# Will this change to a Trainium2 kernel pass its check?

The kernel runs 3 model parts in a row (eva02, sana, gemma270) on the 8 cores of one Trainium2 chip. It is written with Tile and Bass and kept as a source tree under src/, which a build step joins into one file. The check builds it, runs it in the instruction-level simulator with the race detector on, and compares the outputs with a reference. The source before the change passes.

## The change

~~~diff
--- a/src/common/exchange.py
+++ b/src/common/exchange.py
@@ -22,8 +22,19 @@
         for _, route in self._arms():
             self._send(name, out, in_, route(1))
         self.cc.wait_inc(self.sem[name], PAIR_INC, acquire=[out])
+    def to_first(self, name, slot, in_):
+        for rank, route in self._arms():
+            if rank:
+                self._send(name, slot(rank), in_, route(rank))
+    def on_first(self, name, out):
+        for rank, route in self._arms():
+            if rank == 0:
+                core = route.__defaults__[1]
+                total = sum(bin(get_cc_xor_peer_info(core + r, r).peer_dma_mask).count("1") for r in range(1, 8))
+                self.cc.wait_inc(self.sem[name], total, acquire=[out])
+                yield core
 def buffers(t):
     return [t[n][:] for n in ("all_a", "all_b", "own", "h2T_par", "stat_par", "part_in", "every", "h2T_s_par", "part_s_in", "x_in", "x2_all", "parts")]
-def opened(tc, t):
-    return tc.collective(replica_groups=GROUPS, shared_outs=buffers(t), sems=len(NAMES))
+def opened(tc, t, rows):
+    return tc.collective(replica_groups=GROUPS, shared_outs=buffers(t) + [r[:, :] for r in rows], sems=len(NAMES))
 
--- /dev/null
+++ b/src/common/outputs.py
@@ -0,0 +1,13 @@
+from src.common.ops import BF16
+class Gathered:
+    def __init__(self, env, name, tile, width, out):
+        self.env, self.name, self.tile, self.width, self.out = env, name, tile, width, out
+        self.rows = env.nc.dram_tensor(name + "_rows", [1024, width], BF16)
+    def send(self, ex):
+        ex.to_first(self.name, lambda rank: self.rows[rank * 128:rank * 128 + 128, :], self.tile[:, 0:self.width])
+    def store(self, ex):
+        nc = self.env.nc
+        for _ in ex.on_first(self.name, self.rows[:, :]):
+            nc.gpsimd.dma_start(out=self.out[0:128, :], in_=self.tile[:, 0:self.width])
+            nc.gpsimd.dma_start(out=self.out[128:1024, :], in_=self.rows[128:1024, :])
+
--- a/src/common/stream.py
+++ b/src/common/stream.py
@@ -53,7 +53,12 @@
         self.pump(s)
     def settle(self):
         self.credit = {n: (None, 0) for n in self.credit}
-def rows(src, k, cols=None):
+def by_rows(src, k0, k1, pick=lambda v: v, cols=None, step=1):
     src = src[:, :] if cols is None else src[:, cols]
-    return src.rearrange("(k p) c -> p k c", k=k)
+    out = []
+    for k in range(k0, k1, step):
+        n = min(step, k1 - k)
+        part = src[k * 128:(k + n) * 128, :].rearrange("(k p) c -> p k c", k=n)
+        out.append((lambda v, a=k - k0, b=k - k0 + n: pick(v)[:, a:b], part))
+    return out
 
--- a/src/eva02/attention.py
+++ b/src/eva02/attention.py
@@ -42,15 +42,22 @@
     s.pe.wait(*pr.turned[Q, 1])
     mx.prepare(0)
     mix.open(0, mx.read[0] + mx.read[1])
+    warm(7, 3)
     rows = mx.rows(0, 6)
     warm(7, 4)
-    end = mix.chunk(0, 2, rows + [pr.read["val", 1]], between=lambda r: mx.unit(4 + r // 2, r % 2, 3))
+    s.pe.wait(*pr.read["val", 1])
+    def between(r):
+        mx.unit(4 + r // 2, r % 2, 3)
+        if r < 2:
+            warm(4, 2)
+    end = mix.chunk(0, 2, rows, between)
     mx.prepare(1)
     mix.open(1, [])
+    warm(7, 3)
     rows = mx.rows(1, 6)
     warm(7, 4)
     mix.divide(0, 2, end, on_act=False)
-    end = mix.chunk(1, 3, rows)
+    end = mix.chunk(1, 3, rows, between=lambda r: warm(7, 2) if r < 2 else None)
     for i in range(2):
         s.hold(*mix.s_read[i][0], env.arena.pairs[i])
     mix.divide(1, 3, end, on_act=True)
--- a/src/eva02/gate.py
+++ b/src/eva02/gate.py
@@ -1,65 +1,37 @@
 from src.common.ops import FN, MULT
-OWN = {(i, j): (4, 5, 6, 7, 2, 3)[2 * j + i] for i in range(2) for j in range(3)}
-PAR = {(i, j): (0, 1, 4, 5, 6, 7)[2 * j + i] for i in range(2) for j in range(3)}
-class Gate:
-    def __init__(self, env, s, t):
-        self.env, self.s, self.t, self.nc, self.ar = env, s, t, env.nc, env.arena
-        self.silu, self.hid, self.read, self.n = {}, {}, {}, 0
-    def _open(self, banks, i, j):
-        for w in self.read.get(banks[i, j], []):
-            self.s.pe.wait(*w)
-        key, cols = ("e_b_gate", "e_b_up")[i], slice(j * 448, j * 448 + 448)
-        self.env.rows.open(self.env.consts.ones, self.ar.bank(banks[i, j])[:, 0:448], key, cols)
-    def _product(self, banks, src, k, i, j):
-        w = self.loads[k][1][:, i, j * 448:j * 448 + 448]
-        v = self.nc.tensor.matmul(self.ar.bank(banks[i, j])[:, 0:448], src[:, k, :], w, start=False, stop=k == 7)
-        return self.s.pe.sig(v) if k == 7 else v
-    def chunk(self, tile, banks, j, done):
-        nc, s, t, n = self.nc, self.s, self.t, self.n
-        self.n += 1
-        gate, up = banks[0, j], banks[1, j]
+ORDER = (((0, 0), 2), ((0, 1), 3), ((1, 0), 0), ((1, 1), 1), ((0, 2), 2), ((1, 2), 3))
+def run(env, s, t):
+    nc, ar, c = env.nc, env.arena, env.consts
+    loads, silu, hid, read, last = {}, {}, {}, {}, {}
+    for n, ((tile, j), pair) in enumerate(ORDER):
+        src, banks, done = t[("h2T", "h2T_par")[tile]], (2 * pair, 2 * pair + 1), []
+        if j not in loads:
+            loads[j] = [env.stream.take(s) for _ in range(2)]
+        for w in read.get(pair, []):
+            s.pe.wait(*w)
+        for i in range(2):
+            env.rows.open(c.ones, ar.bank(banks[i])[:, 0:448], ("e_b_gate", "e_b_up")[i], slice(j * 448, j * 448 + 448))
+        for i in range(2):
+            for k in range(8):
+                v = nc.tensor.matmul(ar.bank(banks[i])[:, 0:448], src[:, k, :], loads[j][i][1][:, k, :], start=False, stop=k == 7)
+            done.append(s.pe.sig(v))
+            if tile:
+                env.stream.give(s, loads[j][i][0], done[i])
         out = t["hid"][:, tile, j * 448:j * 448 + 448]
         s.act.wait(s.pe, done[0])
         if n > 2:
-            s.act.wait(s.dve, self.hid[n - 3])
-        self.silu[n] = s.act.sig(nc.scalar.activation(out=t["silu"][:, n % 3], in_=self.ar.bank(gate)[:, 0:448], func=FN.Silu))
+            s.act.wait(s.dve, hid[n - 3])
+        silu[n] = s.act.sig(nc.scalar.activation(out=t["silu"][:, n % 3], in_=ar.bank(banks[0])[:, 0:448], func=FN.Silu))
         s.dve.wait(s.pe, done[1])
-        s.dve.wait(s.act, self.silu[n])
-        self.hid[n] = s.dve.sig(nc.vector.tensor_tensor(out=out, in0=self.ar.bank(up)[:, 0:448], in1=t["silu"][:, n % 3], op=MULT))
-        s.dve.wait(s.dve, self.hid[n])
-        self.last = s.dve.sig(nc.vector.bn_stats(out=t["stat"][:, tile, 6 * j:6 * j + 6], in_=out))
-        self.read[gate], self.read[up] = [(s.act, self.silu[n])], [(s.dve, self.hid[n])]
-    def own(self):
-        done = {}
-        self.loads = [None] * 8
-        for i, j in OWN:
-            self._open(OWN, i, j)
-        for k in range(8):
-            self.loads[k] = self.env.stream.take(self.s)
-            for j in range(3):
-                for i in range(2):
-                    done[i, j] = self._product(OWN, self.t["h2T"], k, i, j)
-        for j in range(3):
-            self.chunk(0, OWN, j, (done[0, j], done[1, j]))
-    def partner(self):
-        for j in range(3):
-            done = []
-            for i in range(2):
-                self._open(PAR, i, j)
-                for k in range(8):
-                    p = self._product(PAR, self.t["h2T_par"], k, i, j)
-                done.append(p)
-            self.chunk(1, PAR, j, done)
-        for n, _ in self.loads:
-            self.env.stream.give(self.s, n, p)
-def run(env, s, t):
-    gate, s0 = Gate(env, s, t), env.arena.pairs
-    gate.own()
-    gate.partner()
-    s.hold(s.dve, gate.last, t["stat"], t["hid"])
-    for pair, banks in ((0, (0, 1)), (1, (2, 3)), (2, (4, 5)), (3, (6, 7))):
-        for b in banks:
-            s.hold(*gate.read[b][0], s0[pair])
-    env.nc.scalar.preload_act_table_set("abs_reciprocal_sqrt_and_small")
-    s.uses(t["h2T"], t["h2T_par"], t["silu"], env.consts.half, env.rows.tile)
+        s.dve.wait(s.act, silu[n])
+        hid[n] = s.dve.sig(nc.vector.tensor_tensor(out=out, in0=ar.bank(banks[1])[:, 0:448], in1=t["silu"][:, n % 3], op=MULT))
+        s.dve.wait(s.dve, hid[n])
+        stat = s.dve.sig(nc.vector.bn_stats(out=t["stat"][:, tile, 6 * j:6 * j + 6], in_=out))
+        read[pair] = last[pair] = [(s.act, silu[n]), (s.dve, hid[n])]
+    for pair, readers in last.items():
+        for r in readers:
+            s.hold(*r, ar.pairs[pair])
+    s.hold(s.dve, stat, t["stat"], t["hid"])
+    nc.scalar.preload_act_table_set("abs_reciprocal_sqrt_and_small")
+    s.uses(t["h2T"], t["h2T_par"], t["silu"], c.half, env.rows.tile)
 
--- a/src/eva02/loads.py
+++ b/src/eva02/loads.py
@@ -1,12 +1,13 @@
-from src.common.stream import Load, rows
+from src.common.stream import Load, by_rows
 def loads(g):
-    out = [Load((3, 8, 128), [(lambda v, i=i: v[:, i], rows(g(n), 8)) for i, n in enumerate(("w_q", "w_k", "w_v"))])]
-    for k0, n in ((0, 3), (3, 3), (6, 2)):
-        out.append(Load((n, 1024), [(lambda v: v, rows(g("w_o")[k0 * 128:(k0 + n) * 128, :], n))]))
-    for k in range(8):
-        out.append(Load((2, 1344), [(lambda v, i=i: v[:, i], g(n)[k * 128:k * 128 + 128, :]) for i, n in enumerate(("w_gate", "w_up"))]))
+    qkv = [part for i, n in enumerate(("w_q", "w_k", "w_v")) for part in by_rows(g(n), 0, 8, lambda v, i=i: v[:, i], step=8)]
+    out = [Load((3, 8, 128), qkv)]
+    for a, b in ((0, 3), (3, 6), (6, 8)):
+        out.append(Load((b - a, 1024), by_rows(g("w_o"), a, b)))
+    for j in range(3):
+        out += [Load((8, 448), by_rows(g(n), 0, 8, cols=slice(j * 448, j * 448 + 448), step=2)) for n in ("w_gate", "w_up")]
     for u in range(3):
-        out.append(Load((3, 1024), [(lambda v: v, rows(g("w_down")[u * 384:(u + 1) * 384, :], 3))]))
+        out.append(Load((3, 1024), by_rows(g("w_down"), 3 * u, 3 * u + 3)))
     w = g("w_down")
     out.append(Load((2, 1024), [(lambda v: v[:, 0], w[1152:1280, :]), (lambda v: v[0:64, 1], w[1280:1344, :])]))
     return out
--- a/src/gemma270/layer.py
+++ b/src/gemma270/layer.py
@@ -1,7 +1,7 @@
 from src.gemma270 import attend, leave, mlp, project
-def run(env, t, ex, out):
-    pairs, section = env.arena.pairs, env.lanes.section
-    with section("g_attention") as s:
+def attention_section(env, t, ex):
+    pairs = env.arena.pairs
+    with env.lanes.section("g_attention") as s:
         h = project.first_norm(env, s, t)
         sq = project.products(env, s, t, h)
         ready = project.turned(env, s, t, sq)
@@ -15,6 +15,8 @@
         s.uses(*(t[x] for x in names.split()), env.vec_a.cols, env.consts.half, env.consts.small, *pairs)
     ex.gather("x2", t["x2_all"][:], t["x2_g"][:].rearrange("p k b -> p (k b)"))
     env.stream.settle()
+def mlp_sections(env, t, ex, out):
+    pairs, section = env.arena.pairs, env.lanes.section
     with section("g_mlp") as s:
         n = mlp.norm(env, s, t)
         mlp.down(env, s, t, mlp.gate_up(env, s, t, n))
--- a/src/gemma270/loads.py
+++ b/src/gemma270/loads.py
@@ -1,13 +1,13 @@
-from src.common.stream import Load, rows
+from src.common.stream import Load, by_rows
 KEY_TILES = ((0, 0, 9), (0, 9, 17), (1, 0, 9), (1, 9, 17))
 def keys(g, i):
     b, t0, t1 = KEY_TILES[i]
     return [Load((t1 - t0, 256), [(lambda v: v, g("k_past")[b, 0].rearrange("(p t) e -> p t e", p=128)[:, t0:t1, :])])]
 def weights(g):
-    out = [Load((3, 1024), [(lambda v: v, rows(g("w_q")[0:384, :], 3))]), Load((2, 1024), [(lambda v: v, rows(g("w_q")[384:640, :], 2))])]
-    out.append(Load((2, 5, 256), [(lambda v, i=i: v[:, i], rows(g(n), 5)) for i, n in enumerate(("w_k", "w_v"))]))
-    out += [Load((n, 640), [(lambda v: v, rows(g("w_o")[k * 128:(k + n) * 128, :], n))]) for k, n in ((0, 5), (5, 3))]
-    out.append(Load((2, 5, 256), [(lambda v, i=i: v[:, i], rows(g(n), 5)) for i, n in enumerate(("w_gate", "w_up"))]))
-    out.append(Load((2, 640), [(lambda v: v, rows(g("w_down"), 2))]))
+    out = [Load((n, 1024), by_rows(g("w_q"), k, k + n)) for k, n in ((0, 3), (3, 2))]
+    out.append(Load((2, 5, 256), [x for i, n in enumerate(("w_k", "w_v")) for x in by_rows(g(n), 0, 5, lambda v, i=i: v[:, i], step=5)]))
+    out += [Load((n, 640), by_rows(g("w_o"), k, k + n, step=2)) for k, n in ((0, 5), (5, 3))]
+    out.append(Load((2, 5, 256), [x for i, n in enumerate(("w_gate", "w_up")) for x in by_rows(g(n), 0, 5, lambda v, i=i: v[:, i], step=5)]))
+    out.append(Load((2, 640), by_rows(g("w_down"), 0, 2, step=2)))
     return out
 
--- a/src/sana/layer.py
+++ b/src/sana/layer.py
@@ -17,16 +17,18 @@
     s.hold(*x3, t["x3"])
     s.uses(*(t[n] for n in ("xh_s", "hT_s", "every", "qT", "bd", "mix_s", "mixT", "rden", "y")))
     s.uses(env.consts.half, env.vec_b.cols, env.rows.tile, *env.arena.pairs)
-def run(env, t, ex, loads):
-    section, nc = env.lanes.section, env.nc
-    with section("s_enter") as s:
+def enter_section(env, t, ex, loads):
+    with env.lanes.section("s_enter") as s:
         enter.run(env, s, t, hidden.down_own(env, s, t, loads))
     ex.gather("states", t["every"][:], t["state"][:])
     env.stream.settle()
-    with section("s_attention") as s:
+def attention_section(env, t, ex):
+    with env.lanes.section("s_attention") as s:
         attention(env, s, t)
     ex.to_partner("h2_s", t["h2T_s_par"][:], t["h2T_s"][:])
     env.stream.settle()
+def mlp_sections(env, t, ex):
+    section, nc = env.lanes.section, env.nc
     with section("s_up") as s:
         nc.scalar.preload_act_table_set("gelu_apprx_tanh_and_others")
         up, down = [], []
--- a/src/sana/loads.py
+++ b/src/sana/loads.py
@@ -1,13 +1,13 @@
-from src.common.stream import Load, rows
-def three(w, k0, n=3):
-    return Load((n, 1152), [(lambda v: v, rows(w[k0 * 128:(k0 + n) * 128, :], n))])
+from src.common.stream import Load, by_rows
+def three(w, u):
+    return Load((3, 1152), by_rows(w, 3 * u, 3 * u + 3))
 def loads(g):
-    out = [three(g(n), 3 * u) for n in ("w_k", "w_v", "w_q", "w_o") for u in range(3)]
+    out = [three(g(n), u) for n in ("w_k", "w_v", "w_q", "w_o") for u in range(3)]
     for k in range(0, 9, 2):
         n = min(2, 9 - k)
-        out.append(Load((n, 1440), [(lambda v: v, rows(g("w_mup")[k * 128:(k + n) * 128, :], n))]))
-    out += [three(g("w_mdown"), 3 * u) for u in range(3)]
+        out.append(Load((n, 1440), by_rows(g("w_mup"), k, k + n)))
+    out += [three(g("w_mdown"), u) for u in range(3)]
     w = g("w_mdown")
-    out.append(Load((3, 1152), [(lambda v: v[:, 0:2], rows(w[1152:1408, :], 2)), (lambda v: v[0:32, 2], w[1408:1440, :])]))
+    out.append(Load((3, 1152), by_rows(w, 9, 11) + [(lambda v: v[0:32, 2], w[1408:1440, :])]))
     return out
 
--- a/src/schedule.py
+++ b/src/schedule.py
@@ -1,5 +1,5 @@
 from src.common import exchange
-from src.common.ops import BF16, GROUPS
+from src.common.outputs import Gathered
 from src.eva02 import layer as eva02_layer
 from src.eva02 import loads as eva02_loads
 from src.eva02 import plan as eva02_plan
@@ -12,9 +12,9 @@
 def add_loads(env):
     e, s, g = (lambda n: env.ins["eva02_" + n]), (lambda n: env.ins["sana_" + n]), (lambda n: env.ins["gemma270_" + n])
     eva, sana, st = eva02_loads.loads(e), sana_loads.loads(s), env.stream
-    st.add(eva[:12])
+    st.add(eva[:10])
     st.add(gemma_loads.keys(g, 0))
-    st.add(eva[12:])
+    st.add(eva[10:])
     st.add(gemma_loads.keys(g, 1))
     st.add(sana[:9])
     st.add(gemma_loads.keys(g, 2))
@@ -25,17 +25,16 @@
 def run(env, outs):
     add_loads(env)
     t = env.arena.place_all(eva02_plan.PLAN | sana_plan.PLAN | gemma_plan.plan())
-    with exchange.opened(env.tc, t) as cc:
+    y0, y1 = (Gathered(env, f"y{i}", t[n], w, outs[i]) for i, (n, w) in enumerate((("y", 1024), ("y1", 1152))))
+    with exchange.opened(env.tc, t, [y0.rows, y1.rows]) as cc:
         ex = exchange.Exchange(env.tc, cc)
-        loads = eva02_layer.run(env, t, ex)
-        sana_layer.run(env, t, ex, loads)
-        gemma_layer.run(env, t, ex, outs[2])
-    store(env, t, outs)
-def store(env, t, outs):
-    for name, src, out, width in (("y0_all", "y", outs[0], 1024), ("y1_all", "y1", outs[1], 1152)):
-        rows = env.nc.dram_tensor(name, [1024, width], BF16)
-        with env.tc.collective(replica_groups=GROUPS, shared_outs=[rows[:, :]], sems=1) as cc:
-            inc = cc.remote_dma_broadcast_einops(rows[:, :].rearrange("(r p) f -> r p f", p=128), t[src][:, 0:width], remote_sem=cc.sems[0], repeat="R p f -> S R p f")
-            cc.wait_inc(cc.sems[0], inc, acquire=[rows[:, :]])
-        env.nc.sync.dma_start(out=out[:, :], in_=rows[:, :])
+        sana_layer.enter_section(env, t, ex, eva02_layer.run(env, t, ex))
+        y0.send(ex)
+        sana_layer.attention_section(env, t, ex)
+        y0.store(ex)
+        sana_layer.mlp_sections(env, t, ex)
+        y1.send(ex)
+        gemma_layer.attention_section(env, t, ex)
+        y1.store(ex)
+        gemma_layer.mlp_sections(env, t, ex, outs[2])
 
~~~

## Review

The diff adds warm(7, 3), warm(4, 2) and warm(7, 2) to src/eva02/attention.py and moves the wait on pr.read["val", 1] ahead of mix.chunk. This look asks what warm is in that file, which banks its arguments name, and what stands around the hunk at line 42.

~~~text
$ cat -n src/eva02/attention.py | sed -n '1,75p'
1	from src.common.warm import spin
2	from src.eva02.mixing import Mixing
3	from src.eva02.project import K, Q, V, Projections
4	from src.eva02.scores import Maxima
5	from src.gemma270 import cache
6	def run(env, s, t):
7	    pr, mx, mix = Projections(env, s, t), Maxima(env, s, t), Mixing(env, s, t)
8	    warm = lambda bank, n: spin(env.nc, s, env.arena, bank, env.consts.ident, t["raw"][:, K, 0:512], n, [])
9	    for u in ((K, 0), (K, 1), (Q, 0)):
10	        pr.matmuls(u, range(4))
11	    for u in ((K, 0), (K, 1), (Q, 0)):
12	        pr.finish(u, range(4, 8))
13	    pr.turn((K, 0))
14	    pr.turn((K, 1))
15	    env.stream.pump(s, 14, after=(s.pe, pr.last))
16	    pr.matmuls((V, 0), range(4))
17	    pr.turn((Q, 0))
18	    pr.finish((V, 0), range(4, 8))
19	    pr.matmuls((Q, 1), range(4))
20	    for u in ((K, 0), (K, 1), (Q, 0)):
21	        s.pe.wait(*pr.turned[u])
22	    mx.unit(0, 0, 0, [pr.read[K, 1]])
23	    mx.unit(0, 1, 1, [pr.read[V, 0], pr.read[Q, 0]])
24	    pr.finish((Q, 1), range(4, 8))
25	    mx.unit(1, 0, 0)
26	    pr.matmuls((V, 1), range(4))
27	    pr.turn((Q, 1), on_pool=True)
28	    mx.unit(1, 1, 1)
29	    pr.finish((V, 1), range(4, 8))
30	    env.stream.give(s, pr.load, pr.last)
31	    cache.load_values(env, s, t, s.pe, pr.last)
32	    mx.unit(2, 0, 0)
33	    pr.values(0, 6, pr.free[6])
34	    mx.unit(2, 1, 1)
35	    pr.values(1, 4, [pr.read[V, 1], pr.read[Q, 1]])
36	    s.pe.wait(*pr.free[7][0])
37	    mx.unit(3, 0, 0)
38	    warm(7, 3)
39	    mx.unit(3, 1, 1)
40	    warm(7, 4)
41	    mx.read[3] = [pr.read["val", 0]]
42	    s.pe.wait(*pr.turned[Q, 1])
43	    mx.prepare(0)
44	    mix.open(0, mx.read[0] + mx.read[1])
45	    rows = mx.rows(0, 6)
46	    warm(7, 4)
47	    end = mix.chunk(0, 2, rows + [pr.read["val", 1]], between=lambda r: mx.unit(4 + r // 2, r % 2, 3))
48	    mx.prepare(1)
49	    mix.open(1, [])
50	    rows = mx.rows(1, 6)
51	    warm(7, 4)
52	    mix.divide(0, 2, end, on_act=False)
53	    end = mix.chunk(1, 3, rows)
54	    for i in range(2):
55	        s.hold(*mix.s_read[i][0], env.arena.pairs[i])
56	    mix.divide(1, 3, end, on_act=True)
57	    names = ("all_a", "all_b", "raw", "trig", "turn_a", "turn_b", "qk", "val", "probs", "m_row", "max_part", "max_neg", "max_t", "recip", "mix")
58	    s.uses(*(t[n] for n in names), env.consts.half, env.vec_a.cols)
~~~

Line 8 shows warm as spin from src/common/warm.py, given a bank, t["raw"] and an empty last argument. The new spins go to banks 7 and 4 around mx.rows and mix.chunk. This look asks what spin writes in the bank and whether it waits on earlier readers of it.

~~~text
$ cat -n src/common/warm.py | sed -n '1,20p'
1	def spin(nc, s, arena, bank, lhsT, rhs, n, ready):
2	    for w in ready:
3	        s.pe.wait(*w)
4	    width = rhs.shape[-1]
5	    for _ in range(n):
6	        v = nc.tensor.matmul(arena.bank(bank)[:, 0:width], lhsT, rhs, start=True, stop=True)
7	    return s.pe.sig(v)
~~~

The lines of src/eva02/attention.py import Maxima from src/eva02/scores.py, and its unit and rows methods run between the new spins. This look asks which banks unit, prepare and rows write, who reads them, and which waits stand before a rewrite of bank 3, 4 or 7.

~~~text
$ cat -n src/eva02/scores.py | sed -n '1,60p'
1	from src.common.ops import MAX, MULT, X
2	ROWS = [slice(0, 64), slice(64, 128)]
3	class Maxima:
4	    def __init__(self, env, s, t):
5	        self.s, self.t, self.nc, self.ar, self.c = s, t, env.nc, env.arena, env.consts
6	        self.read = {}
7	    def unit(self, i, half, pair, free=()):
8	        nc, s, qk, banks = self.nc, self.s, self.t["qk"], self.ar.pairs[pair]
9	        for w in list(free) + self.read.get(pair, []):
10	            s.pe.wait(*w)
11	        for h in range(2):
12	            r = ROWS[h]
13	            v = nc.tensor.matmul(banks[:, h * 512:h * 512 + 512], qk[r, 0, i * 128:i * 128 + 128], qk[r, 1, half * 512:half * 512 + 512], start=True, stop=True)
14	        p = s.pe.sig(v)
15	        s.dve.wait(s.pe, p)
16	        n = s.dve.sig(nc.vector.tensor_reduce(out=self.t["max_part"][:, i, half], in_=banks[:].rearrange("p (h c) -> p h c", h=2), axis=X, op=MAX))
17	        self.read[pair] = [(s.dve, n)]
18	    def prepare(self, ch):
19	        nc, s, t = self.nc, self.s, self.t
20	        i4 = slice(ch * 4, ch * 4 + 4)
21	        s.dve.wait(s.dve, s.dve.n)
22	        n = s.dve.sig(nc.vector.tensor_tensor(out=t["max_t"][:], in0=t["max_part"][:, i4, 0], in1=t["max_part"][:, i4, 1], op=MAX))
23	        s.dve.wait(s.dve, n)
24	        self.ready = s.dve.sig(nc.vector.tensor_scalar(out=t["max_neg"][:, :, i4].rearrange("p h i -> p i h"), in0=t["max_t"][:], scalar1=-1.0, scalar2=None, op0=MULT))
25	    def rows(self, ch, bank):
26	        nc, s, t = self.nc, self.s, self.t
27	        for w in self.read[bank // 2]:
28	            s.pe.wait(*w)
29	        s.pe.wait(s.dve, self.ready)
30	        ps = self.ar.bank(bank)
31	        for h in range(2):
32	            for j in range(4):
33	                v = nc.tensor.matmul(ps[h * 64:h * 64 + 1, j * 128:j * 128 + 128], t["max_neg"][:, h, ch * 4 + j:ch * 4 + j + 1], self.c.ident, start=True, stop=True)
34	        p = s.pe.sig(v)
35	        c5 = slice(ch * 512, ch * 512 + 512)
36	        s.dve.wait(s.pe, p)
37	        s.act.wait(s.pe, p)
38	        n = s.dve.sig(nc.vector.tensor_copy(t["m_row"][0:1, c5], ps[0:1, :]))
39	        a = s.act.sig(nc.scalar.copy(t["m_row"][64:65, c5], ps[64:65, :]))
40	        self.read[bank // 2] = [(s.dve, n), (s.act, a)]
41	        return self.read[bank // 2]
~~~

The lines of src/eva02/attention.py import Mixing from src/eva02/mixing.py, whose open, chunk and divide enclose the new spins. This look asks which banks they use, what chunk does with its between argument, and where it waits on its third argument.

~~~text
$ cat -n src/eva02/mixing.py | sed -n '1,60p'
1	from src.common.ops import FN, MULT
2	ROWS = [slice(0, 64), slice(64, 128)]
3	PROBS = 6
4	class Mixing:
5	    def __init__(self, env, s, t):
6	        self.s, self.t, self.nc, self.ar, self.c = s, t, env.nc, env.arena, env.consts
7	        self.n, self.s_read, self.p_read, self.rec_read = 0, [[], []], [None] * PROBS, []
8	    def open(self, ch, waits):
9	        for w in waits:
10	            self.s.pe.wait(*w)
11	        self.ahead = [self._dots(ch, r) for r in range(2)]
12	    def chunk(self, ch, out_pair, waits, between=None):
13	        for w in waits:
14	            self.s.pe.wait(*w)
15	        exps = []
16	        for r in range(9):
17	            if r < 8:
18	                exps.append(self._scores(ch, r))
19	                if between:
20	                    between(r)
21	            if r > 0:
22	                self._products(r - 1, out_pair, exps[r - 1])
23	        return self.s.pe.n
24	    def _dots(self, ch, r):
25	        k, c5 = self.n % 2, slice(ch * 512, ch * 512 + 512)
26	        self.n += 1
27	        for w in self.s_read[k]:
28	            self.s.pe.wait(*w)
29	        for h in range(2):
30	            qk = self.t["qk"]
31	            self.nc.tensor.matmul(self.ar.pairs[k][:, h * 512:h * 512 + 512], qk[ROWS[h], 1, r * 128:r * 128 + 128], qk[ROWS[h], 0, c5], start=True, stop=False)
32	        return k, (self.n - 1) % PROBS
33	    def _scores(self, ch, r):
34	        nc, s, t = self.nc, self.s, self.t
35	        k, slot = self.ahead[r] if r < 2 else self._dots(ch, r)
36	        c5 = slice(ch * 512, ch * 512 + 512)
37	        for h in range(2):
38	            one = slice(h * 64, h * 64 + 1)
39	            v = nc.tensor.matmul(self.ar.pairs[k][:, h * 512:h * 512 + 512], self.c.ones[one, :], t["m_row"][one, c5], start=False, stop=True)
40	        p = s.pe.sig(v)
41	        if self.p_read[slot]:
42	            s.act.wait(*self.p_read[slot])
43	        s.act.wait(s.pe, p)
44	        a = s.act.sig(nc.scalar.activation(out=t["probs"][:, slot].rearrange("p h c -> p (h c)"), in_=self.ar.pairs[k][:, :], func=FN.Exp, scale=0.125))
45	        self.s_read[k] = [(s.act, a)]
46	        return slot, a
47	    def _products(self, r, out_pair, exp):
48	        nc, s, t = self.nc, self.s, self.t
49	        slot, a = exp
50	        s.pe.wait(s.act, a)
51	        for b in range(2):
52	            for h in range(2):
53	                lhs = self.c.ones[:, 0:64] if b else t["val"][:, r, h * 64:h * 64 + 64]
54	                v = nc.tensor.matmul(self.ar.pairs[out_pair][ROWS[h], b * 512:b * 512 + 512], lhs, t["probs"][:, slot, h, :], start=r == 0, stop=r == 7)
55	        self.p_read[slot] = (s.pe, s.pe.sig(v))
56	    def divide(self, ch, out_pair, ready, on_act):
57	        nc, s, t, rec = self.nc, self.s, self.t, self.t["recip"]
58	        o = self.ar.pairs[out_pair]
59	        if on_act:
60	            for w in self.rec_read:
~~~

Lines 12 to 23 of src/eva02/mixing.py open bank 4 with products only after between for r 1, so warm(4, 2) precedes it. But scores.py 27-28 holds the PE wait on the DVE reduction of pair 3, and the new warm(7, 3) stands before mx.rows(1, 6). Hazards: that bank 7 overwrite, stream slot size for (8, 448), semaphore names y0 and y1, lifetimes of y and y1. Which waits do the lanes add?

~~~text
$ cat -n src/common | sed -n '1,60p'
cat: src/common: Is a directory
~~~

The path src/common is a folder, so those lines did not show what the lanes add. The diff edits src/common/stream.py, whose Load takes the shape (8, 448) for w_gate and w_up and whose pump attention.py 15 calls. This look asks how large a slot is, how give and take match loads, and what order settle and pump keep.

~~~text
$ cat -n src/common/stream.py | sed -n '1,60p'
1	from src.common.arena import BF16, SLOTS, SLOT
2	class Load:
3	    def __init__(self, shape, parts):
4	        self.shape, self.parts = shape, parts
5	class Stream:
6	    def __init__(self, tc, arena):
7	        self.nc, self.arena = tc.nc, arena
8	        self.filled = [tc.alloc_semaphore(f"filled{i}") for i in range(SLOTS)]
9	        self.level = [0] * SLOTS
10	        self.slots = [arena.place(f"slot{i}", [128, SLOT // 2], BF16, "ring", i * SLOT) for i in range(SLOTS)]
11	        self.loads, self.issued, self.taken, self.credit, self.target = [], 0, 0, {}, {}
12	    def add(self, loads):
13	        self.loads += loads
14	    def slot(self, n):
15	        return self.slots[n % SLOTS]
16	    def view(self, n):
17	        shape = self.loads[n].shape
18	        size = 1
19	        for d in shape:
20	            size *= d
21	        flat = self.slot(n)[:, 0:size]
22	        if len(shape) == 1:
23	            return flat
24	        names = " ".join("abc"[:len(shape)])
25	        return flat.rearrange(f"p ({names}) -> p {names}", **dict(zip("abc", shape)))
26	    def pump(self, s, upto=None, after=None):
27	        if after:
28	            self.nc.sync.wait_ge(after[0].sem, after[1])
29	        while self.issued < min(upto or len(self.loads), len(self.loads)):
30	            n = self.issued
31	            if n >= SLOTS:
32	                if n - SLOTS not in self.credit:
33	                    return
34	                lane, count = self.credit[n - SLOTS]
35	                if lane is not None:
36	                    self.nc.sync.wait_ge(lane.sem, count)
37	            view = self.view(n)
38	            for pick, src in self.loads[n].parts:
39	                self.nc.sync.dma_start(out=pick(view), in_=src).then_inc(self.filled[n % SLOTS], 16)
40	                self.level[n % SLOTS] += 16
41	            self.target[n] = self.level[n % SLOTS]
42	            s.uses(self.slot(n))
43	            self.issued += 1
44	    def take(self, s):
45	        n = self.taken
46	        self.taken += 1
47	        s.pe.wait_dma(self.filled[n % SLOTS], self.target[n])
48	        s.late.append((self.slot(n), lambda: n in self.credit))
49	        return n, self.view(n)
50	    def give(self, s, n, count):
51	        self.credit[n] = (s.pe, count)
52	        s.hold(s.pe, count, self.slot(n))
53	        self.pump(s)
54	    def settle(self):
55	        self.credit = {n: (None, 0) for n in self.credit}
56	def rows(src, k, cols=None):
57	    src = src[:, :] if cols is None else src[:, cols]
58	    return src.rearrange("(k p) c -> p k c", k=k)
~~~

The diff shows to_first and on_first added to src/common/exchange.py but not the list NAMES. This look asks whether y0 and y1 have semaphores there.

~~~text
$ cat -n src/common/exchange.py | sed -n '1,40p'
1	from concourse import mybir
2	from concourse.replica_groups import get_cc_xor_peer_info
3	from src.common.ops import GROUPS
4	NAMES = ("h_a", "h_b", "mix", "h2", "stats", "part", "states", "h2_s", "part_s", "tokens", "x2", "parts", "y0", "y1")
5	PAIR_INC = 16
6	class Exchange:
7	    def __init__(self, tc, cc):
8	        self.tc, self.cc, self.sem = tc, cc, dict(zip(NAMES, cc.sems))
9	    def gather(self, name, out, in_, pattern="R p f -> S p R f"):
10	        inc = self.cc.remote_dma_broadcast_einops(out, in_, remote_sem=self.sem[name], repeat=pattern)
11	        self.cc.wait_inc(self.sem[name], inc, acquire=[out])
12	    def swap(self, name, out, in_, pattern="R P S F -> S P R F"):
13	        inc = self.cc.remote_dma_broadcast_einops(out, in_, remote_sem=self.sem[name], rearrange=pattern)
14	        self.cc.wait_inc(self.sem[name], inc, acquire=[out])
15	    def _arms(self):
16	        for arm in self.tc.SwitchCoreId([mybir.EngineType.Pool]):
17	            core = arm.logical % 128
18	            yield core % 8, lambda x, arm=arm, core=core: get_cc_xor_peer_info(core, x, node_id_4=arm.node_id_4)
19	    def _send(self, name, out, in_, peer):
20	        self.cc.remote_dma(out, in_, remote_sem=self.sem[name], pid=peer.peer_pid, routing_id=peer.peer_routing_id, dma_engine_mask=peer.peer_dma_mask)
21	    def to_partner(self, name, out, in_):
22	        for _, route in self._arms():
23	            self._send(name, out, in_, route(1))
24	        self.cc.wait_inc(self.sem[name], PAIR_INC, acquire=[out])
25	def buffers(t):
26	    return [t[n][:] for n in ("all_a", "all_b", "own", "h2T_par", "stat_par", "part_in", "every", "h2T_s_par", "part_s_in", "x_in", "x2_all", "parts")]
27	def opened(tc, t):
28	    return tc.collective(replica_groups=GROUPS, shared_outs=buffers(t), sems=len(NAMES))
~~~

The wait methods of the section lanes called in src/eva02/attention.py decide whether the PE is ordered after the DVE reduction without a written wait. This look asks where over src those methods and the arena pairs and bank accessors are defined, and where y, y1 and silu are placed.

~~~text
$ grep -rnE 'def (wait|sig|hold|uses|section|bank|place_all|pump)\b|class (Lane|Section|Arena)|self\.pairs|"(y|y1|silu)":|SLOT|engines?=' src
src/sana/plan.py:17:    "y1": ([128, 1152], BF16, "work", 22144),
src/common/rowbias.py:12:    def wait(self, s):
src/common/arena.py:3:SLOT, SLOTS = 7168, 14
src/common/arena.py:4:SIZES = {"consts": 5120, "rows": 5120, "cache": 34816, "land": 19200, "work": 48128, "ring": SLOTS * SLOT}
src/common/arena.py:9:class Arena:
src/common/arena.py:13:        self.pairs = [ctx.enter_context(nc.psum_tensor(f"pair{i}", [128, 1024], F32)) for i in range(4)]
src/common/arena.py:21:    def place_all(self, plan):
src/common/arena.py:23:    def bank(self, i):
src/common/arena.py:24:        return self.pairs[i // 2][:, i % 2 * 512:i % 2 * 512 + 512]
src/common/stream.py:1:from src.common.arena import BF16, SLOTS, SLOT
src/common/stream.py:8:        self.filled = [tc.alloc_semaphore(f"filled{i}") for i in range(SLOTS)]
src/common/stream.py:9:        self.level = [0] * SLOTS
src/common/stream.py:10:        self.slots = [arena.place(f"slot{i}", [128, SLOT // 2], BF16, "ring", i * SLOT) for i in range(SLOTS)]
src/common/stream.py:15:        return self.slots[n % SLOTS]
src/common/stream.py:26:    def pump(self, s, upto=None, after=None):
src/common/stream.py:31:            if n >= SLOTS:
src/common/stream.py:32:                if n - SLOTS not in self.credit:
src/common/stream.py:34:                lane, count = self.credit[n - SLOTS]
src/common/stream.py:39:                self.nc.sync.dma_start(out=pick(view), in_=src).then_inc(self.filled[n % SLOTS], 16)
src/common/stream.py:40:                self.level[n % SLOTS] += 16
src/common/stream.py:41:            self.target[n] = self.level[n % SLOTS]
src/common/stream.py:47:        s.pe.wait_dma(self.filled[n % SLOTS], self.target[n])
src/common/lanes.py:2:class Lane:
src/common/lanes.py:5:    def sig(self, inst):
src/common/lanes.py:9:    def wait(self, other, n):
src/common/lanes.py:15:class Section:
src/common/lanes.py:21:    def hold(self, lane, n, *tensors):
src/common/lanes.py:23:    def uses(self, *tensors):
src/common/lanes.py:33:class Lanes:
src/common/lanes.py:39:    def section(self, name):
src/eva02/plan.py:17:    "silu": ([128, 3, 448], BF16, "work", 6144),
src/eva02/plan.py:20:    "y": ([128, 1152], BF16, "work", 19840),
~~~

Slots are 7168 bytes at arena.py 3, which holds 3584 two-byte elements, and exchange.py 4 already names y0 and y1. arena.py 24 puts bank 7 in the second half of pairs[3], where unit(7, 1, 3) is reduced. This look asks whether Lane.wait in src/common/lanes.py orders more than the named pair of engines.

~~~text
$ cat -n src/common/lanes.py | sed -n '1,70p'
1	from contextlib import contextmanager
2	class Lane:
3	    def __init__(self, eng, sem):
4	        self.eng, self.sem, self.n, self.seen = eng, sem, 0, {}
5	    def sig(self, inst):
6	        inst.then_inc(self.sem, 1)
7	        self.n += 1
8	        return self.n
9	    def wait(self, other, n):
10	        if n > self.seen.get(id(other), 0):
11	            self.seen[id(other)] = n
12	            self.eng.wait_ge(other.sem, n)
13	    def wait_dma(self, sem, n):
14	        self.eng.wait_ge(sem, n)
15	class Section:
16	    def __init__(self, nc, sems):
17	        self.pe, self.act, self.dve, self.pool = (
18	            Lane(e, s) for e, s in zip((nc.tensor, nc.scalar, nc.vector, nc.gpsimd), sems)
19	        )
20	        self.done, self.all, self.late = {}, [], []
21	    def hold(self, lane, n, *tensors):
22	        self.done.setdefault((lane.sem, n), []).extend(t[:] for t in tensors)
23	    def uses(self, *tensors):
24	        self.all.extend(tensors)
25	    def close(self):
26	        for tensor, given in self.late:
27	            if not given():
28	                self.all.append(tensor)
29	        lanes = [x for x in (self.pe, self.act, self.dve, self.pool) if x.n]
30	        for x in lanes:
31	            self.hold(x, x.n, *self.all)
32	        return self.done
33	class Lanes:
34	    def __init__(self, tc):
35	        self.tc = tc
36	        self.sets = [[tc.alloc_semaphore(f"{e}{i}") for e in ("pe", "act", "dve", "pool")] for i in range(2)]
37	        self.turn = 0
38	    @contextmanager
39	    def section(self, name):
40	        s = Section(self.tc.nc, self.sets[self.turn])
41	        self.turn ^= 1
42	        done = {}
43	        with self.tc.tile_critical(name=name, done=done):
44	            yield s
45	            done.update(s.close())
~~~

The placement hits show y at 19840 and y1 at 22144 in work. This look asks what else src/sana/plan.py places over those bytes.

~~~text
$ cat -n src/sana/plan.py | sed -n '1,50p'
1	from src.common.ops import BF16, F32
2	PLAN = {
3	    "xh_s": ([128, 1152], BF16, "work", 0),
4	    "hT_s": ([128, 9, 128], BF16, "work", 2304),
5	    "kk": ([128, 1152], BF16, "work", 4608),
6	    "vv": ([128, 36, 33], BF16, "work", 6912),
7	    "state": ([128, 297], BF16, "work", 9312),
8	    "every": ([128, 8, 297], BF16, "land", 6336),
9	    "qT": ([128, 9, 128], BF16, "work", 14688),
10	    "bd": ([128, 9, 132], BF16, "work", 16992),
11	    "mix_s": ([128, 1152], BF16, "work", 9920),
12	    "mixT": ([128, 9, 128], BF16, "work", 12224),
13	    "rden": ([128, 3, 12], F32, "work", 14528),
14	    "x3": ([128, 1152], F32, "work", 26752),
15	    "h2T_s": ([128, 9, 128], BF16, "work", 31360),
16	    "hidT_s": ([128, 2, 12, 128], BF16, "work", 33664),
17	    "y1": ([128, 1152], BF16, "work", 22144),
18	    "part_s": ([128, 1152], BF16, "work", 24448),
19	    "h2T_s_par": ([128, 9, 128], BF16, "land", 11104),
20	    "part_s_in": ([128, 1152], BF16, "land", 13408),
21	}
~~~

The lines on y and y1 came from two plan files, while schedule.py in the diff also joins gemma_plan.plan(), which runs before y1.store. This look asks which offsets in work the gemma270 plan gives its tiles, against 22144 and 2304 bytes for y1.

~~~text
$ grep -rnE '"work"|"land"|"rows"|def plan' src/gemma270
src/gemma270/plan.py:14:def plan():
src/gemma270/plan.py:16:           "x_in": ([128, 8, 10], BF16, "land", 15712), "x2_all": ([128, 8, 10], F32, "land", 15872), "parts": ([128, 8, 80], F32, "land", 16192)}
src/gemma270/plan.py:24:        out[name] = (shape, dt, "work", at)
~~~

The exchange lines showed PAIR_INC 16 while the new on_first totals bits of peer_dma_mask per sender, so the increment of one remote_dma decides that wait. This look asks where the library sets peer_dma_mask and how it derives an increment from the mask.

~~~text
$ grep -rnE 'dma_engine_mask|peer_dma_mask|bit_count|def get_cc_xor_peer_info' lib/concourse
(library or docs, not printed)
~~~

lanes.py 9-12 shows that wait issues at most one wait_ge, for the named lane's semaphore. sana/plan.py puts part_s at 24448, where y1 ends (22144 + 2304). gemma270/plan.py 14-24 computes work offsets not printed, and the library grep did not settle remote_dma's increment. Open: those two and the y lifetime. Is the unordered bank 7 overwrite by the second warm(7, 3) what the check reports?

## Verdict

1. The change adds PE spins in src/eva02/attention.py, regroups weight loads, rewrites the gate, and moves the stores of y0 and y1 to earlier places.
2. Weight slots: Load (8, 448) has 3584 two-byte elements, 7168 bytes, exactly SLOT in arena.py 3. That size fits.
3. warm(4, 2) writes bank 4 for r 0 and 1. mixing.py 16-22 and 54 start the products in pair 2 only after between(1), with start=True, and val 1 is now waited for before chunk. Closed. The first new warm(7, 3) follows the spin of line 40 with no new bank 7 writer between. Closed.
4. Main risk: the second new warm(7, 3), after mix.open(1) and before mx.rows(1, 6). The last unit in chunk 0 is unit(7, 1, 3). It fills banks 6 and 7 (arena.py 24), and DVE reduces both (scores.py 16). Before, rows waited on read[3] (scores.py 27-28) ahead of warm(7, 4). Now the spin precedes that wait. spin has an empty ready list; _products and _dots make PE wait on ACT alone, and ACT's waits in _scores (mixing.py 41-43) are on PE. Here Lane.wait adds nothing transitive that orders PE after that DVE reduction. So PE overwrites bank 7 with no order after the DVE read.
5. Left open: remote_dma increments against on_first's total, the lifetimes of y and y1 against other work tiles, the regrouped gate's waits. The bank 7 hazard weighs most and fires: data race.

Forecast: data race.

## The check

~~~text
tile_stack_eva02_sana_gemma270.py: 42 modules, 1621 lines
E   concourse.bass_interp.WorkerRaceCondition: Worker process crashed during simulation: 1 (exit code 1), 2 (exit code 1), 3 (exit code 1), 4 (exit code 1), 5 (exit code 1), 6 (exit code 1), 7 (exit code 1), 8 (exit code 1)
E   Worker 1 raised bass_rust.PsumBankConflict: PSUM bank conflict (core 0): PE WRITE(pair3) and the earlier DVE READ(pair3) both use PSUM bank 7, partitions 0-31, and nothing orders them: the earlier instruction is DVE instruction #45 and engine PE is only synchronized with DVE instructions through #44. Two engines may not access one 2048-byte PSUM bank within the same 32-partition quadrant at the same time, reads included and whether or not their bytes overlap (here partitions 0-127 on DVE and 0-127 on PE): the bank is one single-ported RAM per partition and the hardware does not arbitrate. On trn2 the NEFF runs to completion and NRT reports TRAINIUM_NC_ERROR_TYPE_PSUM_COLLISION (NRT_EXEC_COMPLETED_WITH_ERR, code 1004), a colliding read can return corrupted data and a colliding Activation or DVE write is mostly dropped; measured for every pairing of a PE write, an Activation read or write and a DVE read or write in one block, clean across quadrants and across banks. Order the two with a semaphore wait, or put them on different banks. (neuron-cc's scheduler fences such pairs, in a p
E   Prior Instruction I-767 : DVE TensorReduce wait:S[pe0]>=54 out=[dt.float32@timed_kernel/max_part_165_set+30:[[32, 128], [1, 2]]] in=[dt.float32@pair3_set:[[1024, 128], [512, 2], [1, 512]]] op=AluOpType.max axis=AxisListType.X  update:S[dve0]++1 layer=timed_kernel
E   Current Instruction I-786 :  PE Matmult out=[dt.float32@pair3_set+512:[[1024, 128], [1, 512]]] in=[dt.bfloat16@timed_kernel/raw_137_set+1024:[[3072, 128], [1, 512]], dt.bfloat16@timed_kernel/tables_b_109_set:[[384, 128], [1, 128]]] start_tensor_calc=True stop_tensor_calc=True tile_size=(128, 128) tile_position=(0, 0)  layer=timed_kernel
E   Prior READ AP: PhysicalAccessPattern(ap=[[1024, 128], [512, 2], [1, 512]], offset=0, dtype=dt.float32, dynamic_ap_info=None, memref='pair3', memsetref='pair3_set', shape_register=None, bass_ap=None)
E   Current WRITE AP: PhysicalAccessPattern(ap=[[1024, 128], [1, 512]], offset=512, dtype=dt.float32, dynamic_ap_info=None, memref='pair3', memsetref='pair3_set', shape_register=None, bass_ap=None)
E   Prior Instruction Traceback:
E     File "test_sim_stack_eva02_sana_gemma270.py", line 1161, in test_tile_stack_eva02_sana_gemma270
E       _rtest()
E     File "test_sim_stack_eva02_sana_gemma270.py", line 867, in test_tile_stack_eva02_sana_gemma270
E       _ret = tile_stack_eva02_sana_gemma270_kernel(tc, ins, outs)
E     File "src/main.py:17, in tile_stack_eva02_sana_gemma270_kernel
E       schedule__run(common_env__Env(tc, common_arena__Arena(tc.nc, ctx), ins), outs)
E     File "src/schedule.py:31, in schedule__run
E       sana_layer__enter_section(env, t, ex, eva02_layer__run(env, t, ex))
E     File "src/eva02/layer.py:12, in eva02_layer__run
E       eva02_attention__run(env, s, t)
E     File "src/eva02/attention.py:53, in eva02_attention__run
E       end = mix.chunk(0, 2, rows, between)
E     File "src/eva02/mixing.py:20, in chunk
E       between(r)
E     File "src/eva02/attention.py:50, in between
E       mx.unit(4 + r // 2, r % 2, 3)
E     File "src/eva02/scores.py:16, in unit
E       n = s.dve.sig(nc.vector.tensor_reduce(out=self.t["max_part"][:, i, half], in_=banks[:].rearrange("p (h c) -> p h c", h=2), axis=common_ops__X, op=common_ops__MAX))
E   Current Instruction Traceback:
E     File "test_sim_stack_eva02_sana_gemma270.py", line 1161, in test_tile_stack_eva02_sana_gemma270
E       _rtest()
E     File "test_sim_stack_eva02_sana_gemma270.py", line 867, in test_tile_stack_eva02_sana_gemma270
E       _ret = tile_stack_eva02_sana_gemma270_kernel(tc, ins, outs)
E     File "src/main.py:17, in tile_stack_eva02_sana_gemma270_kernel
E       schedule__run(common_env__Env(tc, common_arena__Arena(tc.nc, ctx), ins), outs)
E     File "src/schedule.py:31, in schedule__run
E       sana_layer__enter_section(env, t, ex, eva02_layer__run(env, t, ex))
E     File "src/eva02/layer.py:12, in eva02_layer__run
E       eva02_attention__run(env, s, t)
E     File "src/eva02/attention.py:56, in eva02_attention__run
E       warm(7, 3)
E     File "src/eva02/attention.py:8, in <lambda>
E       warm = lambda bank, n: common_warm__spin(env.nc, s, env.arena, bank, env.consts.ident, t["raw"][:, eva02_project__K, 0:512], n, [])
E     File "src/common/warm.py:6, in common_warm__spin
E       v = nc.tensor.matmul(arena.bank(bank)[:, 0:width], lhsT, rhs, start=True, stop=True)
E   (The other workers' errors are in this exception's `raised`, and on stderr.)
1 failed
~~~

## Finding the cause

The output answers yes: PE's matmul of warm(7, 3) at attention.py 56 meets the DVE reduction, ordered only through #44. The trace left the lifetime of y1 open, as src/gemma270/plan.py computes its offsets. This look asks which bytes of work that plan fills against 22144 to 24448.

~~~text
$ cat -n src/gemma270/plan.py | sed -n '1,30p'
1	from src.common.ops import BF16, F32
2	SMALL = [
3	    ("turn_c", [128, 2, 5, 2], F32), ("mask", [128, 8], BF16), ("k_new", [128, 2, 128], BF16), ("hand", [128, 8, 5, 2], BF16), ("sq", [128, 80], BF16), ("r_x", [128, 2], F32),
4	    ("h", [128, 5, 2], BF16), ("tmp", [128, 10], F32), ("sq_qk", [128, 20], BF16), ("r_qk", [128, 10], F32),
5	    ("qk_n", [128, 5, 2, 2], F32), ("qk_u", [128, 5, 2, 2], F32), ("qk_w", [128, 5, 2, 2], F32), ("q_T", [128, 4, 2, 2], BF16),
6	    ("v_new", [128, 256], BF16), ("m_part", [128, 8], BF16),
7	    ("m_one", [128, 1], F32), ("m_diag", [128, 8], BF16), ("m_all", [128, 8], F32), ("s_sub", [128, 8, 18], F32),
8	    ("p_T", [128, 2, 18, 4], BF16), ("sums", [128, 8], F32), ("mix_g", [128, 4, 2, 2], BF16), ("r_o", [128, 2], F32),
9	    ("y_n", [128, 10], F32), ("x2_g", [128, 5, 2], F32), ("r_m", [128, 16], F32),
10	    ("h_n", [128, 80], F32), ("h2_g", [128, 5, 16], BF16), ("ge", [128, 2, 16], F32), ("hid_g", [128, 2, 16], BF16),
11	    ("part", [128, 80], F32), ("y_sum", [128, 5, 16], F32), ("out_T", [128, 5, 16], BF16),
12	    ("out_g", [128, 640], BF16),
13	]
14	def plan():
15	    out = {"KT": ([128, 2, 2, 2176], BF16, "cache", 17408), "V": ([128, 2, 17, 256], BF16, "cache", 0),
16	           "x_in": ([128, 8, 10], BF16, "land", 15712), "x2_all": ([128, 8, 10], F32, "land", 15872), "parts": ([128, 8, 80], F32, "land", 16192)}
17	    at = 39808
18	    for name, shape, dt in SMALL:
19	        size = 4 if dt == F32 else 2
20	        for n in shape[1:]:
21	            size *= n
22	        if at + size > 48128:
23	            at = 0
24	        out[name] = (shape, dt, "work", at)
25	        at += -(-size // 32) * 32
26	    return out
~~~

The output names attention.py 50, 53 and 56 in the changed tree. This look asks how the changed lines 36 to 66 read.

~~~text
$ cat -n src/eva02/attention.py | sed -n '36,66p'
36	    s.pe.wait(*pr.free[7][0])
37	    mx.unit(3, 0, 0)
38	    warm(7, 3)
39	    mx.unit(3, 1, 1)
40	    warm(7, 4)
41	    mx.read[3] = [pr.read["val", 0]]
42	    s.pe.wait(*pr.turned[Q, 1])
43	    mx.prepare(0)
44	    mix.open(0, mx.read[0] + mx.read[1])
45	    warm(7, 3)
46	    rows = mx.rows(0, 6)
47	    warm(7, 4)
48	    s.pe.wait(*pr.read["val", 1])
49	    def between(r):
50	        mx.unit(4 + r // 2, r % 2, 3)
51	        if r < 2:
52	            warm(4, 2)
53	    end = mix.chunk(0, 2, rows, between)
54	    mx.prepare(1)
55	    mix.open(1, [])
56	    warm(7, 3)
57	    rows = mx.rows(1, 6)
58	    warm(7, 4)
59	    mix.divide(0, 2, end, on_act=False)
60	    end = mix.chunk(1, 3, rows, between=lambda r: warm(7, 2) if r < 2 else None)
61	    for i in range(2):
62	        s.hold(*mix.s_read[i][0], env.arena.pairs[i])
63	    mix.divide(1, 3, end, on_act=True)
64	    names = ("all_a", "all_b", "raw", "trig", "turn_a", "turn_b", "qk", "val", "probs", "m_row", "max_part", "max_neg", "max_t", "recip", "mix")
65	    s.uses(*(t[n] for n in names), env.consts.half, env.vec_a.cols)
~~~

The diff regroups the eva02 loads and leaves attention.py 15 with pump(s, 14), so the load indices matter. The last output did not touch them. This look asks where over src loads are taken, given or pumped.

~~~text
$ grep -rnE 'stream\.|\.take\(|\.give\(|by_rows|import .*rows' src
src/sana/layer.py:24:    env.stream.settle()
src/sana/layer.py:29:    env.stream.settle()
src/sana/layer.py:48:    env.stream.settle()
src/sana/layer.py:52:            env.stream.give(s, n, done[2])
src/sana/layer.py:64:    env.stream.settle()
src/sana/mlp.py:8:    loads = [env.stream.take(s) for _ in range(3)]
src/sana/mlp.py:16:        env.stream.give(s, n, p)
src/sana/mlp.py:35:            loads.append(env.stream.take(s))
src/sana/mlp.py:43:            env.stream.give(s, loads[k // 2][0], n)
src/sana/mlp.py:60:            loads.append(env.stream.take(s))
src/sana/enter.py:33:            load, w = env.stream.take(s)
src/sana/enter.py:40:            env.stream.give(s, load, done[-1] if u == 2 else s.pe.sig(v))
src/sana/loads.py:1:from src.common.stream import Load, by_rows
src/sana/loads.py:3:    return Load((3, 1152), by_rows(w, 3 * u, 3 * u + 3))
src/sana/loads.py:8:        out.append(Load((n, 1440), by_rows(g("w_mup"), k, k + n)))
src/sana/loads.py:11:    out.append(Load((3, 1152), by_rows(w, 9, 11) + [(lambda v: v[0:32, 2], w[1408:1440, :])]))
src/sana/attend.py:6:    loads = [env.stream.take(s) for _ in range(3)]
src/sana/attend.py:25:        env.stream.give(s, n, p)
src/common/stream.py:56:def by_rows(src, k0, k1, pick=lambda v: v, cols=None, step=1):
src/gemma270/layer.py:17:    env.stream.settle()
src/gemma270/mlp.py:20:    load, w = env.stream.take(s)
src/gemma270/mlp.py:28:    env.stream.give(s, load, done[1])
src/gemma270/mlp.py:37:    load, w = env.stream.take(s)
src/gemma270/mlp.py:43:    env.stream.give(s, load, p)
src/gemma270/project.py:17:    (a, wa), (b, wb), (c, wkv) = (env.stream.take(s) for _ in range(3))
src/gemma270/project.py:28:        env.stream.give(s, n, p)
src/gemma270/leave.py:6:    (a, wa), (b, wb) = env.stream.take(s), env.stream.take(s)
src/gemma270/leave.py:13:    env.stream.give(s, a, p)
src/gemma270/leave.py:14:    env.stream.give(s, b, p)
src/gemma270/cache.py:11:    load, w = env.stream.take(s)
src/gemma270/cache.py:25:    env.stream.give(s, load, p)
src/gemma270/loads.py:1:from src.common.stream import Load, by_rows
src/gemma270/loads.py:7:    out = [Load((n, 1024), by_rows(g("w_q"), k, k + n)) for k, n in ((0, 3), (3, 2))]
src/gemma270/loads.py:8:    out.append(Load((2, 5, 256), [x for i, n in enumerate(("w_k", "w_v")) for x in by_rows(g(n), 0, 5, lambda v, i=i: v[:, i], step=5)]))
src/gemma270/loads.py:9:    out += [Load((n, 640), by_rows(g("w_o"), k, k + n, step=2)) for k, n in ((0, 5), (5, 3))]
src/gemma270/loads.py:10:    out.append(Load((2, 5, 256), [x for i, n in enumerate(("w_gate", "w_up")) for x in by_rows(g(n), 0, 5, lambda v, i=i: v[:, i], step=5)]))
src/gemma270/loads.py:11:    out.append(Load((2, 640), by_rows(g("w_down"), 0, 2, step=2)))
src/eva02/layer.py:14:    env.stream.settle()
src/eva02/layer.py:18:    env.stream.settle()
src/eva02/layer.py:22:    env.stream.settle()
(56 lines in all)
~~~

The hits list 56 lines, cut at 40, and show cache.py 11 taking one load. The gemma plan starts at 39808 and y1 ends at 24448, so only a wrap could meet it; its sizes likely fit below 48128. The increment per remote_dma stays open. Where does lib/concourse/tile.py set it?

~~~text
$ grep -rnE 'def remote_dma|def wait_inc|bit_count|increment|remote_inc' lib/concourse/tile.py
(library or docs, not printed)
~~~

The hits show the eva02 layer settling the stream at lines 14, 18 and 22. This look asks in which order src/eva02/layer.py runs the gate, the key loads and down, against the new place of keys at index 10.

~~~text
$ cat -n src/eva02/layer.py | sed -n '1,40p'
1	from src.eva02 import attention, gate, hidden, mlp_in, own_norm
2	from src.gemma270 import cache
3	def run(env, t, ex):
4	    section, g = env.lanes.section, lambda n: env.ins["eva02_" + n]
5	    with section("e_norm") as s:
6	        own_norm.run(env, s, t, g)
7	    for name, out, src in (("h_a", "all_a", "hT_a"), ("h_b", "all_b", "hT_b")):
8	        ex.gather(name, t[out][:], t[src][:].rearrange("p a b -> p (a b)"))
9	    with section("e_tables") as s:
10	        own_norm.tables(env, s, t)
11	    with section("e_attention") as s:
12	        attention.run(env, s, t)
13	    ex.swap("mix", t["own"][:], t["mix"][:])
14	    env.stream.settle()
15	    with section("e_out") as s:
16	        mlp_in.run(env, s, t)
17	    ex.to_partner("h2", t["h2T_par"][:], t["h2T"][:])
18	    env.stream.settle()
19	    with section("e_gate") as s:
20	        gate.run(env, s, t)
21	    ex.to_partner("stats", t["stat_par"][:], t["stat"][:])
22	    env.stream.settle()
23	    with section("e_down") as s:
24	        cache.turn_keys(env, s, t, 0, [2, 3], lanes=(s.act, s.dve))
25	        s.uses(env.arena.pairs[1])
26	        loads = hidden.down_partner(env, s, t)
27	    ex.to_partner("part", t["part_in"][:], t["part_out"][:])
28	    env.stream.settle()
29	    return loads
~~~

src/eva02/layer.py 19 to 26 runs the gate and then the key load before down, which matches the diff's cut at 10. The library grep pointed to lib/concourse/tile.py line 1108 for remote_dma and 727 for wait_inc. This look asks how much one remote_dma adds at its receiver.

~~~text
$ cat -n lib/concourse/tile.py | sed -n '1108,1165p'
(library or docs, not printed)
~~~

on_first calls wait_inc inside an arm for one core alone. This look asks what wait_inc demands of such a call.

~~~text
$ cat -n lib/concourse/tile.py | sed -n '727,800p'
(library or docs, not printed)
~~~

tile.py 1108 to 1139 pass the engine mask on without stating the increment; line 1156 gives one per engine for the fused form, so on_first's bit count likely matches. The docstring of wait_inc lets the arms of a switch announce different totals on a slot and asks that the call come after the core's own transfers of the announced set. Does a PE wait on mx.read[3] ahead of the spin at attention.py 56 clear the bank 7 conflict?

The message names PSUM bank 7: a PE matmul of warm(7, 3), attention.py 56, writes pair3 while the DVE tensor_reduce of scores.py 16, DVE instruction #45, is not ordered before it. That reduction belongs to the last mx.unit(7, 1, 3) of chunk 0, issued from between at attention.py 50. PE had waited only through #44, for the previous unit. After that unit, mixing.py 27-28 and 50 make PE wait on ACT, and spin gets an empty ready list. The wait on read[3] comes in mx.rows(1, 6), scores.py 27-28, one line after the spin. The change set it off by adding warm(7, 3) between mix.open(1, []) and mx.rows(1, 6); before, the first spin there came after rows.

~~~diff
--- a/src/eva02/attention.py
+++ b/src/eva02/attention.py
@@ -53,6 +53,8 @@
     end = mix.chunk(0, 2, rows, between)
     mx.prepare(1)
     mix.open(1, [])
+    for w in mx.read[3]:
+        s.pe.wait(*w)
     warm(7, 3)
     rows = mx.rows(1, 6)
     warm(7, 4)
~~~

The check should pass: PE waits for DVE #45 before warm(7, 3), so bank 7 has one user. The added wait cannot block, since that reduction depends on an earlier PE signal alone. A failure elsewhere, in the deferred stores, would be a separate cause.

~~~text
tile_stack_eva02_sana_gemma270.py: 42 modules, 1623 lines
Relative error of output 0 in the simulator: 4.787e-03
Relative error of output 1 in the simulator: 4.311e-03
Relative error of output 2 in the simulator: 5.640e-03
1 passed
~~~

## Why

The change put warm(7, 3) between mix.open(1, []) and mx.rows(1, 6) in src/eva02/attention.py. Its PE matmuls write bank 7, the second half of pair3, which the DVE tensor_reduce of mx.unit(7, 1, 3) (scores.py 16) reads. spin gets an empty ready list, and the PE wait on mx.read[3] stands inside rows, one line later. The check raised PsumBankConflict within WorkerRaceCondition: PE was synchronized with DVE only through #44, and the read was #45. The patch, only a PE wait on mx.read[3] ahead of that spin, passed, which isolates the missing order.

In the three versions shown, the first bank 7 spin after mx.unit(7, 1, 3) held where a PE wait on that unit's DVE reduction came first, inside rows or written out, and failed where the spin came ahead of that wait.

Read before the verdict: src/eva02/attention.py:1-75, src/common/warm.py:1-20, src/eva02/scores.py:1-60, src/eva02/mixing.py:1-60, src/common:1-60, src/common/stream.py:1-60, src/common/exchange.py:1-40, src/common/lanes.py:1-70, src/sana/plan.py:1-50.
